# Will this change to a Trainium2 kernel pass its check?

The kernel runs 3 model parts in a row (persimmon, moonl, qwen317) on the 8 cores of one Trainium2 chip. It is written with Tile and Bass and kept as a source tree under src/, which a build step joins into one file. The check builds it, runs it in the instruction-level simulator with the race detector on, and compares the outputs with a reference. The source before the change passes.

## The change

~~~diff
--- a/src/common/places.py
+++ b/src/common/places.py
@@ -5,7 +5,7 @@
 CONST = {
     "ident": _const(0, 256), "mask": _const(256, 256), "ones": _const(512, 256), "pick": _const(768, 32),
     "vec": _const(800, 480), "eps": (32 / 1024, 1280 / 1024, 1312 / 1024), "own16": _const(1344, 32), "own": _const(1376, 192),
-    "source": _const(9248, 64), "vec_rows": _const(1632, 256), "vec_raw": _const(1888, 256), "pick_i": _const(2848, 1152),
+    "source": _const(9248, 96), "vec_rows": _const(1632, 256), "vec_raw": _const(1888, 256), "pick_i": _const(2848, 1152),
     "stats": (160 / 1024, *((2144 + 160 * i) / 1024 for i in range(4))),
     "rows": _const(4000, 4096),
     "x_own": _const(8096, 4096),
@@ -49,7 +49,7 @@
     "q_h": (4, W + 31), "q_part": (1, W + 35), "q_arrived": (8, W + 36), "q_y2": (1, W + 44), "q_one": (0.125, W + 45),
     "q_qk": (1, W + 45.125), "q_u": (1, W + 46.125), "q_t": (1, W + 28), "q_sq2": (1, W + 29), "q_qkv": (0.75, W + 30),
     "q_qm": (1, A + 10), "q_p": (1, A + 11), "q_pT": (1, A + 12), "q_dot": (0.5, A + 13), "q_fresh": (0.0625, A + 13.5),
-    "q_mix": (0.125, A + 13.625),
+    "q_mix": (0.1875, A + 13.625),
 }
 PLACES = CONST | PERSIMMON | MOONL | QWEN
 
--- a/src/persimmon/ln2.py
+++ b/src/persimmon/ln2.py
@@ -29,6 +29,5 @@
         rows = norm(ctx, plan)
         own, ring = ctx.tile("h2", [P, c.KT * n], BF), Banks(ctx, "turn2", [5, 6])
         turn.with_gain(ctx, ring, rows, lambda k: own[:, k * n : k * n + n], "persimmon_g_m", "persimmon_b_m", step=2)
-        warm.pe(ctx, 7, values)
     plan.hg, plan.hg_arrived = gather_chunks(ctx, "ln2", "h2_all", own, n, CHUNKS)
 
--- a/src/qwen317/attention.py
+++ b/src/qwen317/attention.py
@@ -41,7 +41,7 @@
         for k in range(c.ST):
             nc.tensor.matmul(out[:, :, b], plan.v_past[:, b, k, :], by_head[:, k, b % c.GROUPS, :, b], start=False,
                              stop=b == c.BATCH - 1 and k == c.ST - 1)
-    plan.mix = ctx.tile("q_mix", [P, 3 * c.BATCH], BF)
-    nc.gpsimd.memset(plan.mix[:, c.PAIR :], 0.0)
-    evac.copy(ctx, plan.mix[:, : c.PAIR], out[:].rearrange("p d b -> p (d b)"))
+    plan.mix = ctx.tile("q_mix", [P, 5 * c.BATCH], BF)
+    nc.gpsimd.memset(plan.mix[:], 0.0)
+    evac.copy(ctx, plan.mix[:, 16:80].rearrange("p (d z b) -> p d z b", d=2, b=c.BATCH)[:, :, 0, :], out[:])
 
--- a/src/qwen317/loads.py
+++ b/src/qwen317/loads.py
@@ -31,7 +31,7 @@
         evac.copy(ctx, plan.kT[quarter // 2][:, at : at + 2, :], ps[:])
 def masks(ctx, plan):
     g = ctx.nc.gpsimd
-    plan.of_batch, plan.source = ctx.tile("of_batch", [P, c.BATCH, c.PAIR], BF), ctx.tile("source", [P, c.PAIR], BF)
+    plan.of_batch, plan.source = ctx.tile("of_batch", [P, c.BATCH, c.PAIR], BF), ctx.tile("source", [P, 3 * OWN], BF)
     plan.own_row, plan.head = ctx.tile("own_row", [P, c.PAIR], BF), ctx.tile("head", [P, 2], F32)
     def where(tile, pattern, base, row, op=ALU.is_equal, fill=0.0):
         g.affine_select(tile, tile, pattern=pattern, compare_op=op, fill=fill, base=base, channel_multiplier=row)
@@ -40,7 +40,7 @@
         where(plan.of_batch[:, :, 16 * d : 16 * d + 16], [[1, 16], [-1, 16]], 0, 0)
     g.memset(plan.source[:], 0.0)
     pid, rows = ctx.nc.sync.partition_id(), slice(OWN * c.SOURCE, OWN * c.SOURCE + OWN)
-    small(ctx, plan.source[64:80, :OWN], ctx.const.ident[rows, bass.ds(pid * OWN, OWN)], "sync")
+    small(ctx, plan.source[64:80, OWN : 2 * OWN], ctx.const.ident[rows, bass.ds(pid * OWN, OWN)], "sync")
     g.memset(plan.own_row[:], 0.0)
     by_four = plan.own_row[:].rearrange("p (d e f) -> p d e f", d=2, f=4)
     for n in range(c.GROUPS):
--- a/src/qwen317/out.py
+++ b/src/qwen317/out.py
@@ -3,28 +3,34 @@
 from src.common.types import BF, CORES, F32, P
 from src.qwen317 import config as c
 from src.qwen317.take import OWN
+HALF = 256
+def _quarters():
+    return [(a, half, slice(16 - 16 * half, 48 - 16 * half)) for half in range(2) for a in range(4)]
 def begin(ctx, plan, y1):
-    plan.part_ps = Banks(ctx, "q_o", [3]).next([P, 512], F32)
-    for a in range(4):
-        lo = 512 * a % c.BEFORE
-        ctx.nc.tensor.matmul(plan.part_ps[32 * a : 32 * a + 32, :], plan.source[OWN, :], y1[OWN, lo : lo + 512], start=True, stop=False)
+    plan.part_ps = Banks(ctx, "q_o", [3]).next([P, HALF], F32)
+    for a, half, window in _quarters():
+        lo = (512 * a + HALF * half) % c.BEFORE
+        ctx.nc.tensor.matmul(plan.part_ps[32 * a : 32 * a + 32, :], plan.source[OWN, window], y1[OWN, lo : lo + HALF],
+                             start=half == 0, stop=False)
 def send(ctx, plan):
     nc, ps = ctx.nc, plan.part_ps
     for d in range(2):
-        for a in range(4):
-            nc.tensor.matmul(ps[32 * a : 32 * a + 32, :], plan.mix[:, 16 * d : 16 * d + 32], plan.w_o[:, d, 512 * a : 512 * a + 512],
-                             start=False, stop=d == 1)
-    part = ctx.tile("q_part", [P, 512], BF)
+        for a, half, window in _quarters():
+            lo, at = 512 * a + HALF * half, window.start + 32 * d
+            nc.tensor.matmul(ps[32 * a : 32 * a + 32, :], plan.mix[:, at : at + 32], plan.w_o[:, d, lo : lo + HALF],
+                             start=False, stop=d == 1 and half == 1)
+    part = ctx.tile("q_part", [P, HALF], BF)
     nc.scalar.copy(part[:], ps[:])
-    plan.parts = ctx.tile("q_arrived", [P, CORES, 512], BF)
+    plan.parts = ctx.tile("q_arrived", [P, CORES, HALF], BF)
     exchange.gather(ctx, "out", plan.parts[:], part[:])
 def store(ctx, plan):
     nc = ctx.nc
-    y = Banks(ctx, "q_y2", [0]).next([P, 512], F32)
+    y = Banks(ctx, "q_y2", [0]).next([P, HALF], F32)
     for r in range(CORES):
         nc.tensor.matmul(y[:], ctx.const.ident[:], plan.parts[:, r, :], start=r == 0, stop=r == CORES - 1)
-    y2 = ctx.tile("q_y2", [P, 512], BF)
+    y2 = ctx.tile("q_y2", [P, HALF], BF)
     nc.vector.tensor_copy(y2[:], y[:])
-    for a in range(4):
-        (nc.sync, nc.scalar)[a % 2].dma_start(out=ctx.outs[2][:, 512 * a : 512 * a + 512], in_=y2[32 * a : 32 * a + 16, :])
+    for n, (a, half, _) in enumerate(_quarters()):
+        lo, row = 512 * a + HALF * half, 32 * a + 16 * half
+        (nc.sync, nc.scalar)[n % 2].dma_start(out=ctx.outs[2][:, lo : lo + HALF], in_=y2[row : row + 16, :])
 
--- a/src/schedule.py
+++ b/src/schedule.py
@@ -96,17 +96,17 @@
         m_down.tile(ctx, before, 1)
         take.send(ctx, plan)
         m_down.tile(ctx, before, 2)
-        m_down.tile(ctx, before, 3)
-        m_down.send(ctx, before, "m_down", (0, 1, 2, 3), ctx.trigger)
         turn_keys()
         out.begin(ctx, plan, before.y)
         take.copies(ctx, plan)
         ps = q_heads.project(ctx, plan)
         q_heads.norm_and_turn(ctx, plan, ps)
+        m_down.tile(ctx, before, 3)
+        m_down.send(ctx, before, "m_down", (0, 1, 2, 3), ctx.trigger)
+        s = q_attention.scores(ctx, plan)
+        q_attention.softmax(ctx, plan, s)
         m_down.collect(ctx, before, (0, 1, 2, 3), before.last_sums)
-        s = q_attention.scores(ctx, plan)
         exchange.publish(ctx, "1", 1, before.y, [(0, m.TILES)])
-        q_attention.softmax(ctx, plan, s)
         q_attention.mix(ctx, plan)
         out.send(ctx, plan)
         warm.pe(ctx, 14, plan.w_o[:, 0, :512])
~~~

## Review

The change moves the source tile's size, q_mix's size, the m_down tile 3 and send order, and removes a warm call. What do the places in src/common/places.py say about the neighbours of source and q_mix?

~~~text
$ cat -n src/common/places.py | sed -n '1,80p'
1	SBUF_KB = 207.5
2	W, A = 16.5, 145.0
3	def _const(byte, size):
4	    return (size / 1024, byte / 1024)
5	CONST = {
6	    "ident": _const(0, 256), "mask": _const(256, 256), "ones": _const(512, 256), "pick": _const(768, 32),
7	    "vec": _const(800, 480), "eps": (32 / 1024, 1280 / 1024, 1312 / 1024), "own16": _const(1344, 32), "own": _const(1376, 192),
8	    "source": _const(9248, 64), "vec_rows": _const(1632, 256), "vec_raw": _const(1888, 256), "pick_i": _const(2848, 1152),
9	    "stats": (160 / 1024, *((2144 + 160 * i) / 1024 for i in range(4))),
10	    "rows": _const(4000, 4096),
11	    "x_own": _const(8096, 4096),
12	    "q_raw": _const(8096, 1024), "own_row": _const(9120, 64), "head": _const(9184, 32), "head_block": _const(9216, 32),
13	    "table": _const(12192, 3072), "swing": _const(15264, 1536),
14	    "m_turn_k": _const(12192, 512), "m_turn_q": _const(12704, 512), "m_cs": _const(13216, 256),
15	    "q_table": _const(13472, 2048), "of_batch": _const(15520, 1024),
16	}
17	PERSIMMON = {
18	    "w_qk_in": (16, W + 24), "w_v_in": (8, W + 40), "w_qkv": (24, W),
19	    "w_o": (16, *(W + 24 + 16 * a for a in range(4))),
20	    "w_up": (16, *(W + 88.5 + 16 * m for m in range(2))),
21	    "w_down": (8, W, W + 8, W + 16, W + 120.5),
22	    "h": (24, A), "b_qkv": (1.5, A + 59.5), "bias": (1.5, W + 124.5), "moments": (1 / 32, A + 56.5), "first_moments": (1 / 32, A + 56.625, A + 56.6875), "all_moments": (1 / 4, A + 56.75), "x_mine": (4, A + 47), "b_col": (1, A + 57),
23	    "x": (4, *(W + 88.5 + 4 * i for i in range(6))), "n1": (4, *(W + 112.5 + 4 * i for i in range(3))),
24	    "qT": (6, A + 24), "kT": (3, A + 30), "v": (3, A + 33), "sq": (2, A + 36), "qn": (2, A + 38, A + 40), "turned": (1, A + 42, A + 43),
25	    "tmp": (2, A + 44), "p": (1.5, A + 47, A + 48.5, A + 50), "pT": (1.5, A + 51.5, A + 53, A + 54.5),
26	    "one": (1 / 32, *(A + 56 + i / 32 for i in range(16))), "mix_out": (3, A + 56.5), "mix_in": (3, A + 59.5),
27	    "cs": (0.5, A + 46), "gains": (0.5, A + 46.5),
28	    "x1": (8, A + 24), "n2": (4, A + 32), "h2": (3, A + 36), "h2_all": (9, A, A + 3, A + 9, A + 15),
29	    "hid": (12, A + 39), "relu": (1.5, A + 51, A + 52.5, A + 54), "y0": (4, A + 51),
30	    "part": (6, A + 56, A + 32), "arrived": (6, *(A + 6 * a for a in range(4))),
31	}
32	MOONL = {
33	    "m_w_q": (54, W + 24), "m_w_kv": (10.5, W + 78),
34	    "m_w_lift": (18, W + 88.5), "m_w_kT": (9, W + 106.5),
35	    "m_w_o": (12, W, W + 12, A + 39),
36	    "m_w_gu": (24, W + 24), "m_w_down": (12, W + 48),
37	    "m_n1": (3, W + 115.5), "m_h": (2, W + 118.5), "m_lat_own": (1, W + 120.5), "m_lat": (5, A), "m_latT": (5, A + 5),
38	    "m_qT": (2, A + 10), "m_rot": (1.5, A + 12), "m_t1": (3, A + 13.5), "m_t2": (3, W + 121.5), "m_rotT": (1, W + 124.5),
39	    "m_qL": (5.75, A + 32), "m_p": (1.25, A + 56, A + 57.25, A + 58.5), "m_pT": (2, A + 18, A + 20), "m_mixL": (5.75, A + 24),
40	    "m_mixT": (2, A + 30), "m_one": (1 / 32, *(A + 55 + i / 32 for i in range(16))), "m_sq": (1, A + 38),
41	    "m_x3": (6, A + 32), "m_n3": (3, A + 39), "m_h3": (2, A + 42), "m_h3_all": (7.5, W + 88.5, W + 91, W + 96),
42	    "m_hid": (5, A + 44), "m_th": (1.25, A + 10, A + 11.25), "m_gate": (1.25, A + 12.5, A + 13.75),
43	    "m_part": (3, A + 55, A + 58, W + 103.5, W + 88.5), "m_arrived": (3, A, A + 3, A + 6, A + 16, A + 19), "m_y1": (3, W + 116),
44	}
45	QWEN = {
46	    "k_past": (4, A + 10, W + 106.5, W + 84, W + 110.5), "v_past": (16, W),
47	    "q_kT": (8, W + 16, A + 24), "q_w_qkv": (16, W + 60), "q_w_o": (8, W + 76),
48	    "q_sums": (1 / 32, A + 61), "q_sq": (1, A + 22.5), "q_n": (4, W + 119), "q_hT_own": (0.5, W + 123), "q_hT": (4, W + 24),
49	    "q_h": (4, W + 31), "q_part": (1, W + 35), "q_arrived": (8, W + 36), "q_y2": (1, W + 44), "q_one": (0.125, W + 45),
50	    "q_qk": (1, W + 45.125), "q_u": (1, W + 46.125), "q_t": (1, W + 28), "q_sq2": (1, W + 29), "q_qkv": (0.75, W + 30),
51	    "q_qm": (1, A + 10), "q_p": (1, A + 11), "q_pT": (1, A + 12), "q_dot": (0.5, A + 13), "q_fresh": (0.0625, A + 13.5),
52	    "q_mix": (0.125, A + 13.625),
53	}
54	PLACES = CONST | PERSIMMON | MOONL | QWEN
~~~

The source tile now ends at byte 9344 (9248 plus 96), inside x_own (8096 to 12192). The place of q_mix now ends at A+13.8125 and its tile of 160 bytes at A+13.78125, both past A+13.75 where the second m_gate slot starts, and also lies in k_past A+10 to A+14 and in m_t1. The hazards are a gate overlap, the PSUM banks of the moved tile 3 and queue order. What order does src/schedule.py give?

~~~text
$ cat -n src/schedule.py | sed -n '45,124p'
45	    q_loads.tables(ctx, later)
46	    finish = down.run(ctx, plan, lambda a: moonl_begins(ctx, plan, after, a), lambda a: load_ahead(ctx, plan, after, a))
47	    ctx.stage()
48	    return finish, later
49	def load_ahead(ctx, before, plan, a):
50	    if a:
51	        ctx.stream.hold(before.sent[a])
52	        m_loads.o(ctx, plan, a - 1)
53	    if a == 1:
54	        m_loads.turn_lift(ctx, plan)
55	def moonl_begins(ctx, before, plan, a):
56	    plan.y0 = before.y
57	    if a < latent.CHUNKS:
58	        latent.squares(ctx, plan, a)
59	    if a == latent.CHUNKS - 1:
60	        latent.norm(ctx, plan)
61	def moonl(ctx, plan, after, finish_before):
62	    latent.turn_own(ctx, plan)
63	    latent.project(ctx, plan)
64	    with ctx.tc.manual_schedule(engines={mybir.EngineType.PE}):
65	        query.run(ctx, plan, lambda: latent.turn_all(ctx, plan))
66	        finish_before()
67	    ctx.stream.hold(plan.lat_arrived)
68	    keys = [q_loads.keys(ctx, quarter) for quarter in range(4)]
69	    m_loads.mlp(ctx, plan)
70	    q_loads.weights(ctx, after)
71	    m_attention.run(ctx, plan)
72	    m_attention.lift(ctx, plan)
73	    ctx.stage()
74	    m_oproj.run(ctx, plan)
75	    ctx.stage()
76	    ring = Banks(ctx, "kT", [2, 3])
77	    for quarter in (0, 1):
78	        q_loads.turn_keys(ctx, after, quarter, keys[quarter], ring)
79	    ctx.stage()
80	    q_loads.gain(ctx, after)
81	    ctx.stream.hold(plan.hg_arrived)
82	    q_loads.values(ctx, after)
83	    m_up.run(ctx, plan)
84	    exchange.publish(ctx, "0", 0, plan.y0, [(0, p.TILES)], plan.hg_arrived)
85	    ctx.stage()
86	    return lambda: [q_loads.turn_keys(ctx, after, quarter, keys[quarter], Banks(ctx, "kT", [5, 7])) for quarter in (2, 3)]
87	def moonl_ends_and_qwen(ctx, before, plan, turn_keys):
88	    ctx.const.log_and_exp(ctx)
89	    m_down.begin(ctx, before)
90	    with ctx.tc.manual_schedule(engines=ENGINES):
91	        m_down.tile(ctx, before, m_down.FIRST)
92	        m_down.send(ctx, before, "m_first", (m_down.FIRST,))
93	        m_down.tile(ctx, before, 0)
94	        m_down.collect(ctx, before, (m_down.FIRST,), before.sums, lambda a: take.squares(ctx, plan, before.y, a))
95	        take.normed(ctx, plan, before.y)
96	        m_down.tile(ctx, before, 1)
97	        take.send(ctx, plan)
98	        m_down.tile(ctx, before, 2)
99	        m_down.tile(ctx, before, 3)
100	        m_down.send(ctx, before, "m_down", (0, 1, 2, 3), ctx.trigger)
101	        turn_keys()
102	        out.begin(ctx, plan, before.y)
103	        take.copies(ctx, plan)
104	        ps = q_heads.project(ctx, plan)
105	        q_heads.norm_and_turn(ctx, plan, ps)
106	        m_down.collect(ctx, before, (0, 1, 2, 3), before.last_sums)
107	        s = q_attention.scores(ctx, plan)
108	        exchange.publish(ctx, "1", 1, before.y, [(0, m.TILES)])
109	        q_attention.softmax(ctx, plan, s)
110	        q_attention.mix(ctx, plan)
111	        out.send(ctx, plan)
112	        warm.pe(ctx, 14, plan.w_o[:, 0, :512])
113	        out.store(ctx, plan)
114	def run(ctx):
115	    first, second = Persimmon(), Moonl()
116	    finish, third = persimmon(ctx, first, second)
117	    turn_keys = moonl(ctx, second, third, finish)
118	    moonl_ends_and_qwen(ctx, second, third, turn_keys)
~~~

Lines 90 to 113 of src/schedule.py run under manual_schedule, with m_down.send formerly before turn_keys. Which banks, semaphores and buffers do tile, send and collect of src/moonl/down.py use?

~~~text
$ cat -n src/moonl/down.py | sed -n '1,40p'
1	from src.common import order, sums
2	from src.common.arena import Banks
3	from src.common.exchange import Exchange
4	from src.common.pipeline import Pipeline
5	from src.common.types import ALU, BF, F32, OWN, P
6	from src.moonl import config as c
7	FIRST = c.TILES - 1
8	def begin(ctx, plan):
9	    plan.arrived = {i: ctx.tile("m_arrived", [P, c.WIDTH], BF) for i in range(c.TILES)}
10	    plan.y, plan.parts = ctx.tile("m_y1", [c.MY_TOKENS, c.WIDTH], BF), {}
11	    plan.pipe, plan.ring, plan.sums = Pipeline(ctx, "m_down"), Banks(ctx, "m_down", (0, 1, 2)), Banks(ctx, "m_sum", [6])
12	    plan.last_sums = Banks(ctx, "m_sums", [6, 1, 2])
13	def tile(ctx, plan, i):
14	    nc, part = ctx.nc, ctx.tile("m_part", [P, c.WIDTH], BF)
15	    banks = [plan.ring.next([P, 512], F32) for _ in range(c.WIDTH // 512)]
16	    with plan.pipe.section() as s:
17	        for a, y in enumerate(banks):
18	            cols = slice(512 * a, 512 * a + 512)
19	            for k in range(c.HT):
20	                last = nc.tensor.matmul(y[:], plan.hid[:, k, i].rearrange("p r j -> p (r j)"), plan.w_down[:, k, cols],
21	                                        start=k == 0, stop=k == c.HT - 1)
22	            engine = ("act", "dve")[(a + i) % 2]
23	            s.wait(engine, "full", s.add("full", last))
24	            s.add(engine, nc.scalar.mul(part[:, cols], y[:], 0.5) if engine == "act" else nc.vector.tensor_scalar_mul(part[:, cols], y[:], 0.5))
25	        s.finish([plan.hid, plan.w_down], "full")
26	        s.finish([part, *banks], "act", "dve")
27	    plan.parts[i] = part
28	def send(ctx, plan, stream, tiles, behind=None):
29	    with Exchange(ctx, [plan.arrived[i][:] for i in tiles], stream) as ex:
30	        for i in tiles:
31	            ex.scatter(plan.arrived[i][:], plan.parts[i][:], "R (S j) f -> S (R j) f", j=OWN)
32	            if behind is not None:
33	                order.behind(ctx, ex.trigger, behind, "the decode layer's rows go first")
34	def collect(ctx, plan, tiles, ring, done=lambda a: None):
35	    n, lo, hi = c.MY_TOKENS, 32 * (OWN * min(tiles) // 32), OWN * (max(tiles) + 1)
36	    for a in range(0, c.WIDTH, 512):
37	        y = ring.next([n, 512], F32)
38	        sums.groups(ctx, y, lambda i: plan.arrived[i][:, a : a + 512], tiles, False)
39	        ctx.nc.vector.tensor_tensor(plan.y[lo:hi, a : a + 512], y[lo:hi, :], plan.x3[lo:hi, a : a + 512], ALU.add)
40	        done(a // 512)
~~~

The schedule named q_attention scores, softmax and mix. Which banks and tiles does src/qwen317/attention.py use in each?

~~~text
$ cat -n src/qwen317/attention.py | sed -n '1,46p'
1	from src.common import evac
2	from src.common.arena import Banks
3	from src.common.types import ACT, ALU, AX, BF, F32, P
4	from src.qwen317 import config as c
5	def scores(ctx, plan):
6	    nc, one = ctx.nc, plan.one
7	    ps = Banks(ctx, "q_qT", [5]).next([P, c.ROWS], BF)
8	    nc.tensor.transpose(ps[:], plan.qkv[:, 0, :], ctx.const.ident[:])
9	    qm = ctx.tile("q_qm", [P, c.BATCH, c.PAIR], BF)
10	    nc.vector.tensor_tensor(qm[:], ps[:, : c.PAIR].unsqueeze(1).broadcast_to([P, c.BATCH, c.PAIR]), plan.of_batch[:], ALU.mult)
11	    s = Banks(ctx, "q_s", [4]).next([c.ROWS, c.PAST], F32)
12	    for b in range(c.BATCH):
13	        g = b % c.GROUPS
14	        nc.tensor.matmul(s[32 * g : 32 * g + 32, :], qm[:, b, :], plan.kT[b // 8][:, b % 8, :], start=b < c.GROUPS,
15	                         stop=b >= c.BATCH - c.GROUPS)
16	    dot = ctx.tile("q_dot", [c.ROWS, c.HEAD], F32)
17	    nc.vector.tensor_tensor(dot[:], plan.qkv[:, 0, :], plan.qkv[:, 1, :], ALU.mult)
18	    nc.vector.reduce_sum(one[:, 12:13], dot[:], axis=AX.X)
19	    return s
20	def softmax(ctx, plan, s):
21	    nc, one = ctx.nc, plan.one
22	    plan.p, plan.fresh = ctx.tile("q_p", [c.ROWS, c.PAST], BF), ctx.tile("q_fresh", [c.ROWS, c.PAIR], BF)
23	    nc.vector.reduce_max(one[:, 13:14], s[:], axis=AX.X)
24	    nc.vector.tensor_scalar(one[:, 14:15], one[:, 13:14], one[:, 12:13], -1.0, ALU.max, ALU.mult)
25	    nc.scalar.activation(plan.p[:], s[:], ACT.Exp, bias=one[:, 14:15], scale=1.0, accum_out=one[:, 15:16])
26	    nc.scalar.activation(one[:, 16:17], one[:, 12:13], ACT.Exp, bias=one[:, 14:15], scale=1.0)
27	    nc.vector.tensor_tensor(one[:, 17:18], one[:, 15:16], one[:, 16:17], ALU.add)
28	    nc.vector.reciprocal(one[:, 18:19], one[:, 17:18])
29	    nc.vector.tensor_scalar_mul(plan.p[:], plan.p[:], one[:, 18:19])
30	    nc.vector.tensor_scalar(plan.fresh[:], plan.own_row[:], one[:, 16:17], one[:, 18:19], ALU.mult, ALU.mult)
31	def mix(ctx, plan):
32	    nc = ctx.nc
33	    ps, pT = Banks(ctx, "q_pT", [7]).next([P, c.ST, c.ROWS], BF), ctx.tile("q_pT", [P, c.ST, c.ROWS], BF)
34	    for k in range(c.ST):
35	        nc.tensor.transpose(ps[:, k, :], plan.p[:, 128 * k : 128 * k + 128], ctx.const.ident[:])
36	    evac.copy(ctx, pT[:], ps[:])
37	    out = Banks(ctx, "q_mix", [5]).next([P, 2, c.BATCH], F32)
38	    nc.tensor.matmul(out[:].rearrange("p d b -> p (d b)"), plan.qkv[:, 2, :], plan.fresh[:], start=True, stop=False)
39	    by_head = pT[:].rearrange("p k (g d b) -> p k g d b", g=c.GROUPS, d=2)
40	    for b in range(c.BATCH):
41	        for k in range(c.ST):
42	            nc.tensor.matmul(out[:, :, b], plan.v_past[:, b, k, :], by_head[:, k, b % c.GROUPS, :, b], start=False,
43	                             stop=b == c.BATCH - 1 and k == c.ST - 1)
44	    plan.mix = ctx.tile("q_mix", [P, 3 * c.BATCH], BF)
45	    nc.gpsimd.memset(plan.mix[:, c.PAIR :], 0.0)
46	    evac.copy(ctx, plan.mix[:, : c.PAIR], out[:].rearrange("p d b -> p (d b)"))
~~~

The diff puts q_heads.project and norm_and_turn ahead of tile 3. Which banks do they take in src/qwen317/heads.py?

~~~text
$ cat -n src/qwen317/heads.py | sed -n '1,27p'
1	from src.common import norms
2	from src.common.arena import Banks
3	from src.common.types import ACT, ALU, BF, F32
4	from src.qwen317 import config as c
5	def project(ctx, plan):
6	    ps = Banks(ctx, "q_qkv", [4]).next([c.ROWS, 4, c.HEAD], F32)
7	    for k in range(c.KT):
8	        ctx.nc.tensor.matmul(ps[:], plan.h[:, k, :], plan.w_qkv[:, k, :], start=k == 0, stop=k == c.KT - 1)
9	    return ps
10	def norm_and_turn(ctx, plan, ps):
11	    nc = ctx.nc
12	    one = plan.one = ctx.tile("q_one", [c.ROWS, 32], F32)
13	    qk, u, t, sq = (ctx.tile(name, [c.ROWS, 2, c.HEAD], F32) for name in ("q_qk", "q_u", "q_t", "q_sq2"))
14	    plan.qkv = ctx.tile("q_qkv", [c.ROWS, 3, c.HEAD], BF)
15	    nc.vector.tensor_scalar_mul(u[:, 0, :], ps[:, 1, :], plan.head[:, 1:2])
16	    nc.vector.scalar_tensor_tensor(qk[:, 0, :], ps[:, 0, :], plan.head[:, 0:1], u[:, 0, :], ALU.mult, ALU.add)
17	    nc.scalar.copy(qk[:, 1, :], ps[:, 2, :])
18	    for n in range(2):
19	        nc.scalar.activation(sq[:, n, :], qk[:, n, :], ACT.Square, accum_out=one[:, n : n + 1])
20	    norms.inverse_root(ctx, one[:, 2:4], one[:, 0:2], c.EPS, 1.0 / c.HEAD)
21	    nc.scalar.copy(plan.qkv[:, 2, :], ps[:, 3, :])
22	    nc.vector.tensor_tensor(u[:], qk[:], plan.table[:, :, 0, :], ALU.mult)
23	    for lo, other in ((0, 64), (64, 0)):
24	        nc.vector.tensor_tensor(t[:, :, lo : lo + 64], qk[:, :, other : other + 64], plan.table[:, :, 1, lo : lo + 64], ALU.mult)
25	    nc.vector.tensor_tensor(u[:], u[:], t[:], ALU.add)
26	    for n in range(2):
27	        nc.vector.tensor_scalar_mul(plan.qkv[:, n, :], u[:, n, :], one[:, 2 + n : 3 + n])
~~~

The diff puts take.copies ahead of the moved send. Which banks and tiles does src/qwen317/take.py hold, and what is OWN?

~~~text
$ cat -n src/qwen317/take.py | sed -n '1,32p'
1	from src.common import exchange, norms
2	from src.common.arena import Banks
3	from src.common.types import ACT, ALU, BF, CORES, F32, P
4	from src.qwen317 import config as c
5	OWN = slice(64, 80)
6	def squares(ctx, plan, y1, a):
7	    if a == 0:
8	        plan.sums = ctx.tile("q_sums", [P, 8], F32)
9	    sq = ctx.tile("q_sq", [P, 512], BF)
10	    ctx.nc.scalar.activation(sq[OWN, :], y1[OWN, 512 * a : 512 * a + 512], ACT.Square, accum_out=plan.sums[OWN, a : a + 1])
11	def normed(ctx, plan, y1):
12	    nc, s = ctx.nc, plan.sums
13	    nc.vector.scalar_tensor_tensor(s[OWN, 3:4], s[OWN, 0:1], 2.0, s[OWN, 1:2], ALU.mult, ALU.add)
14	    nc.vector.tensor_tensor(s[OWN, 4:5], s[OWN, 3:4], s[OWN, 2:3], ALU.add)
15	    norms.inverse_root(ctx, s[OWN, 5:6], s[OWN, 4:5], c.EPS, 1.0 / c.WIDTH, OWN)
16	    n = plan.n = ctx.tile("q_n", [P, c.WIDTH], BF)
17	    nc.vector.tensor_scalar_mul(n[OWN, : c.BEFORE], y1[OWN, :], s[OWN, 5:6])
18	    nc.vector.tensor_copy(n[OWN, c.BEFORE :], n[OWN, : c.WIDTH - c.BEFORE])
19	def send(ctx, plan):
20	    nc = ctx.nc
21	    spread, ps = plan.n[OWN, :].rearrange("t (p k) -> t k p", k=c.KT), Banks(ctx, "q_hT", [7]).next([P, c.KT, c.BATCH], BF)
22	    for k in range(c.KT):
23	        nc.tensor.transpose(ps[:, k, :], spread[:, k, :], ctx.const.ident[OWN, OWN])
24	    own, plan.hT = ctx.tile("q_hT_own", [P, c.KT * c.BATCH], BF), ctx.tile("q_hT", [P, CORES, c.KT * c.BATCH], BF)
25	    nc.vector.tensor_copy(own[:], ps[:].rearrange("p k b -> p (k b)"))
26	    plan.arrived = exchange.gather(ctx, "take", plan.hT[:], own[:])
27	def copies(ctx, plan):
28	    plan.h = ctx.tile("q_h", [P, c.KT, c.ROWS], BF)
29	    got = plan.hT[:, c.SOURCE, :].rearrange("p (k b) -> p k b", b=c.BATCH)
30	    for lo, engine in ((0, ctx.nc.vector.tensor_copy), (8, ctx.nc.scalar.copy)):
31	        out = plan.h[:, lo : lo + 8, :].rearrange("p k (r b) -> p k r b", b=c.BATCH)
32	        engine(out, got[:, lo : lo + 8, :].unsqueeze(2).broadcast_to([P, 8, c.ROWS // c.BATCH, c.BATCH]))
~~~

The source tile and the keys of the cache come from src/qwen317/loads.py. What do its lines show of these and the other tiles?

~~~text
$ cat -n src/qwen317/loads.py | sed -n '1,72p'
1	import concourse.bass as bass
2	from src.common import evac
3	from src.common.arena import Banks
4	from src.common.stream import small
5	from src.common.types import ALU, BF, F32, OWN, P
6	from src.qwen317 import config as c
7	def weights(ctx, plan):
8	    plan.w_qkv = ctx.tile("q_w_qkv", [P, c.KT, 512], BF)
9	    plan.w_o = ctx.tile("q_w_o", [P, c.HEADS_A_KEY, c.WIDTH], BF)
10	    ctx.stream.load(plan.w_qkv, *((plan.w_qkv[:, :, lo:hi], ctx.ins[f"qwen317_w_{name}"].rearrange("(p k) c -> p k c", p=P))
11	                                  for name, lo, hi in (("q", 0, 256), ("k", 256, 384), ("v", 384, 512))))
12	    ctx.stream.rows(plan.w_o, ctx.ins["qwen317_w_o"], order="(k p) c -> p k c")
13	def cache(ctx, name):
14	    return ctx.ins[f"qwen317_{name}_past"].rearrange("b h (p s) e -> p b (h s) e", s=c.ST)
15	def values(ctx, plan):
16	    plan.v_past = ctx.tile("v_past", [P, c.BATCH, c.ST, c.HEAD], BF)
17	    ctx.stream.load(plan.v_past, *((plan.v_past[:, b : b + 8], cache(ctx, "v")[:, b : b + 8]) for b in (0, 8)))
18	def keys(ctx, quarter):
19	    k_past = ctx.tile("k_past", [P, 4, c.ST, c.HEAD], BF)
20	    ctx.stream.load(k_past, (k_past[:], cache(ctx, "k")[:, 4 * quarter : 4 * quarter + 4]))
21	    return k_past
22	def turn_keys(ctx, plan, quarter, k_past, ring):
23	    if quarter == 0:
24	        plan.kT = [ctx.tile("q_kT", [P, 8, c.PAST], BF) for _ in range(2)]
25	    for b in range(0, 4, 2):
26	        ps = ring.next([P, 2, c.PAST], BF)
27	        for a in range(2):
28	            for s in range(c.ST):
29	                ctx.nc.tensor.transpose(ps[:, a, 128 * s : 128 * s + 128], k_past[:, b + a, s, :], ctx.const.ident[:])
30	        at = 4 * (quarter % 2) + b
31	        evac.copy(ctx, plan.kT[quarter // 2][:, at : at + 2, :], ps[:])
32	def masks(ctx, plan):
33	    g = ctx.nc.gpsimd
34	    plan.of_batch, plan.source = ctx.tile("of_batch", [P, c.BATCH, c.PAIR], BF), ctx.tile("source", [P, c.PAIR], BF)
35	    plan.own_row, plan.head = ctx.tile("own_row", [P, c.PAIR], BF), ctx.tile("head", [P, 2], F32)
36	    def where(tile, pattern, base, row, op=ALU.is_equal, fill=0.0):
37	        g.affine_select(tile, tile, pattern=pattern, compare_op=op, fill=fill, base=base, channel_multiplier=row)
38	    g.memset(plan.of_batch[:], 1.0)
39	    for d in range(c.HEADS_A_KEY):
40	        where(plan.of_batch[:, :, 16 * d : 16 * d + 16], [[1, 16], [-1, 16]], 0, 0)
41	    g.memset(plan.source[:], 0.0)
42	    pid, rows = ctx.nc.sync.partition_id(), slice(OWN * c.SOURCE, OWN * c.SOURCE + OWN)
43	    small(ctx, plan.source[64:80, :OWN], ctx.const.ident[rows, bass.ds(pid * OWN, OWN)], "sync")
44	    g.memset(plan.own_row[:], 0.0)
45	    by_four = plan.own_row[:].rearrange("p (d e f) -> p d e f", d=2, f=4)
46	    for n in range(c.GROUPS):
47	        where(by_four[:, :, :, n], [[-16, 2], [-4, 4]], -33 * n, 1, ALU.not_equal, 1.0)
48	    g.memset(plan.head[:], 0.0)
49	    for n in range(c.ROWS // 16):
50	        block = ctx.tile("head_block", [P, 1], F32)
51	        g.memset(block[:], 1.0)
52	        where(block[:], [[0, 1]], -16 * n, 1, ALU.is_ge)
53	        where(block[:], [[0, 1]], 16 * n + 15, -1, ALU.is_ge)
54	        g.tensor_tensor(plan.head[:, n % 2 : n % 2 + 1], plan.head[:, n % 2 : n % 2 + 1], block[:], ALU.add)
55	def tables(ctx, plan):
56	    nc = ctx.nc
57	    plan.table = ctx.tile("q_table", [c.ROWS, 2, 2, c.HEAD], F32)
58	    raw = ctx.tile("q_raw", [c.ROWS, 4, c.HEAD], BF)
59	    for n, name in enumerate(("cos", "sin")):
60	        for half in range(2):
61	            small(ctx, raw[:, n, 64 * half : 64 * half + 64], ctx.ins[f"qwen317_{name}"].broadcast_to([c.ROWS, 64]), "gpsimd")
62	    for n, name in enumerate(("g_qn", "g_kn")):
63	        small(ctx, raw[:, 2 + n, :], ctx.ins[f"qwen317_{name}"].unsqueeze(0).broadcast_to([c.ROWS, c.HEAD]), "gpsimd")
64	    for n, factor in enumerate((c.SCALE, 1.0)):
65	        nc.vector.scalar_tensor_tensor(plan.table[:, n, 0, :], raw[:, 0, :], factor, raw[:, 2 + n, :], ALU.mult, ALU.mult)
66	        for half in range(2):
67	            lo, other = 64 * half, 64 - 64 * half
68	            nc.vector.scalar_tensor_tensor(plan.table[:, n, 1, lo : lo + 64], raw[:, 1, lo : lo + 64], factor * (2 * half - 1),
69	                                           raw[:, 2 + n, other : other + 64], ALU.mult, ALU.mult)
70	def gain(ctx, plan):
71	    for k in range(c.KT):
72	        ctx.nc.vector.tensor_scalar_mul(plan.w_qkv[:, k, :], plan.w_qkv[:, k, :], ctx.const.col("qwen317_g_a", k))
~~~

Constants of Qwen and Moonl decide widths. What values do the config files hold for PAIR, BATCH, BEFORE, SOURCE and TILES?

~~~text
$ grep -rnE '^(  )*[A-Z][A-Z0-9_, ]* = ' src
src/qwen317/config.py:1:BATCH, WIDTH, HEAD, PAST, HEADS_A_KEY = 16, 2048, 128, 512, 2
src/qwen317/config.py:2:BEFORE = 1536
src/qwen317/config.py:3:EPS = 1e-6
src/qwen317/config.py:4:SCALE = 0.088388348
src/qwen317/config.py:5:KT = WIDTH // 128
src/qwen317/config.py:6:ST = PAST // 128
src/qwen317/config.py:7:GROUPS = 4
src/qwen317/config.py:8:PAIR = HEADS_A_KEY * BATCH
src/qwen317/config.py:9:ROWS = GROUPS * PAIR
src/qwen317/config.py:10:SOURCE = 7
src/qwen317/config.py:11:EIGHT = ("core_a", "core_b", "hbm")
src/qwen317/config.py:12:SHARDS = {
src/qwen317/take.py:5:OWN = slice(64, 80)
src/moonl/latent.py:5:CHUNKS = c.WIDTH // 512
src/moonl/down.py:7:FIRST = c.TILES - 1
src/moonl/config.py:2:TOKENS, WIDTH, HEADS, NOPE, ROT, LAT, HIDDEN = 640, 1536, 12, 128, 64, 384, 4096
src/moonl/config.py:3:HEAD_Q = NOPE + ROT
src/moonl/config.py:4:EPS = 1e-6
src/moonl/config.py:5:SCALE = 0.093819419
src/moonl/config.py:6:TILES = TOKENS // 128
src/moonl/config.py:7:KT = WIDTH // 128
src/moonl/config.py:8:LT = LAT // 128
src/moonl/config.py:9:PAIRS = HEADS // 2
src/moonl/config.py:10:MY_TOKENS = TILES * OWN
src/moonl/config.py:11:ROWS = PAIRS * OWN
src/moonl/config.py:12:MY_HIDDEN = HIDDEN // CORES
src/moonl/config.py:13:HT = MY_HIDDEN // 128
src/moonl/config.py:14:EIGHT = ("core_a", "core_b", "hbm")
src/moonl/config.py:15:SHARDS = {"moonl_w_gate": (None, EIGHT), "moonl_w_up": (None, EIGHT), "moonl_w_down": (EIGHT, None)}
src/moonl/up.py:5:RING, SLOTS = 6, 2
src/moonl/attention.py:6:ORDER = (4, 3, 2, 1, 0)
src/moonl/attention.py:7:BEHIND = 2
src/moonl/oproj.py:7:CHUNKS = (2, 4, 6)
src/common/warm.py:3:BANK = 7
src/common/arena.py:3:KB = 1024
src/common/arena.py:4:BANK = 2 * KB
src/common/arena.py:5:SIZE = {"bfloat16": 2, "float32": 4}
src/common/stream.py:3:RING = 10
src/common/consts.py:4:FIRST = [("persimmon_g_a", 16), ("persimmon_b_a", 16)]
src/common/consts.py:5:LATER = [("persimmon_g_m", 16), ("persimmon_b_m", 16), ("moonl_g_a", 12), ("moonl_g_m", 12), ("qwen317_g_a", 16)]
(89 lines in all)
~~~

Read lines show tile 3 on banks 0 to 2; the code now ahead of it takes 5, 7, 3 and 4. Still open are the manual semaphores of the sections. How does src/common/pipeline.py gate tiles and count?

~~~text
$ cat -n src/common/pipeline.py | sed -n '1,29p'
1	ENGINE = {"act": "scalar", "dve": "vector"}
2	class Pipeline:
3	    def __init__(self, ctx, name, counters=("full", "act", "dve")):
4	        self.ctx, self.name, self.sections = ctx, name, 0
5	        self.sem = {c: ctx.tc.alloc_semaphore(f"{name}_{c}") for c in counters}
6	    def section(self):
7	        self.sections += 1
8	        return Section(self)
9	class Section:
10	    def __init__(self, pipe):
11	        self.nc, self.sem, self.done = pipe.ctx.nc, pipe.sem, {}
12	        self.count = dict.fromkeys(pipe.sem, 0)
13	        self.guard = pipe.ctx.tc.tile_critical(name=f"{pipe.name}_{pipe.sections}", done=self.done)
14	    def __enter__(self):
15	        self.guard.__enter__()
16	        return self
17	    def __exit__(self, *error):
18	        return self.guard.__exit__(*error)
19	    def add(self, counter, instruction):
20	        instruction.then_inc(self.sem[counter], 1)
21	        self.count[counter] += 1
22	        return self.count[counter]
23	    def wait(self, engine, counter, count):
24	        if count > 0:
25	            getattr(self.nc, ENGINE.get(engine, engine)).wait_ge(self.sem[counter], count)
26	    def finish(self, tiles, *counters):
27	        for c in counters:
28	            if self.count[c]:
29	                self.done.setdefault((self.sem[c], self.count[c]), []).extend(tiles)
~~~

The placement table put the second m_gate slot at A+13.75, now under the end of q_mix. How does src/moonl/up.py free the gate tiles?

~~~text
$ cat -n src/moonl/up.py | sed -n '1,49p'
1	from src.common.arena import Banks
2	from src.common.pipeline import Pipeline
3	from src.common.types import ACT, ALU, BF, CORES, F32, OWN, P
4	from src.moonl import config as c
5	RING, SLOTS = 6, 2
6	def run(ctx, plan):
7	    nc, n = ctx.nc, c.MY_TOKENS
8	    plan.hid = ctx.tile("m_hid", [P, c.HT, c.TILES, CORES, OWN], BF)
9	    ring = Banks(ctx, "m_gu", range(2, 2 + RING))
10	    banks = [ring.next([P, 4, n], F32) for _ in range(RING)]
11	    ths, gates = ([ctx.tile(name, [P, 4, n], F32) for _ in range(SLOTS)] for name in ("m_th", "m_gate"))
12	    with Pipeline(ctx, "m_up", ("full", "act", "mid", "dve")).section() as s:
13	        begun = 0
14	        for m in range(c.HT):
15	            ys = {}
16	            for half in range(2):
17	                for part in range(2):
18	                    s.wait("tensor", "dve", (begun - RING) // 2 + 1)
19	                    ys[half, part] = banks[begun % RING]
20	                    begun += 1
21	            step = 1 if m == 0 else len(plan.hg)
22	            for first in range(0, len(plan.hg), step):
23	                for (half, part), y in ys.items():
24	                    for lo, hi, h in plan.hg[first : first + step]:
25	                        h4 = h[:].rearrange("p r (k t) -> p r k t", t=n)
26	                        for k in range(lo, hi):
27	                            last = nc.tensor.matmul(y[:], plan.w_gu[:, part, k, 128 * m : 128 * m + 128],
28	                                                    h4[:, 4 * half : 4 * half + 4, k - lo, :], start=k == 0, stop=k == c.KT - 1)
29	                    if hi == c.KT:
30	                        full = s.add("full", last)
31	                        _finish(ctx, plan, s, m, half, part, y, full, ths, gates)
32	        s.finish([plan.w_gu, *(h for _, _, h in plan.hg)], "full")
33	        s.finish([plan.hid, *banks, *ths, *gates], "dve")
34	def _finish(ctx, plan, s, m, half, part, y, full, ths, gates):
35	    nc, pair = ctx.nc, s.count["dve"]
36	    th, gate = ths[pair % SLOTS], gates[pair % SLOTS]
37	    if part == 0:
38	        s.wait("act", "full", full)
39	        s.wait("act", "dve", pair - SLOTS + 1)
40	        s.wait("dve", "act", s.add("act", nc.scalar.activation(th[:], y[:], ACT.Tanh, scale=0.5)))
41	        s.add("mid", nc.vector.scalar_tensor_tensor(gate[:], th[:], 1.0, y[:], ALU.add, ALU.mult))
42	        return
43	    out = plan.hid[:, m, :, 4 * half : 4 * half + 4, :].rearrange("p i r j -> p r i j")
44	    g4, u4 = (t.rearrange("p r (i j) -> p r i j", j=OWN) for t in (gate[:], y[:]))
45	    s.wait("dve", "full", full)
46	    s.wait("dve", "mid", s.count["mid"])
47	    for a in range(4):
48	        last = nc.vector.tensor_tensor(out[:, a], g4[:, a], u4[:, a], ALU.mult)
49	    s.add("dve", last)
~~~

Both gate tiles end with the same dve count in src/moonl/up.py, line 33. Which lines of docs cover critical sections and manual order?

~~~text
$ grep -rnE 'manual_schedule|tile_critical.*(clear|semaphore|wait)|shared_outs|wait_inc.*(Pool|gpsimd|engine)|prepare|trigger.*order' docs
(library or docs, not printed)
~~~

The grep pointed to docs/trainium-docs/programming-models/02-tile.md lines 118 to 194. What do these lines say of a section with done=?

~~~text
$ cat -n docs/trainium-docs/programming-models/02-tile.md | sed -n '116,195p'
(library or docs, not printed)
~~~

Lines 116 to 195 of 02-tile.md say that sections with done= can share a listed semaphore: its values count from each section's entry, and the increments that a core makes itself are held back while the count of the section before is short, unlike those from other cores. The m_down sections list full, act and dve, which only their own core adds to, so the moved tile 3 counts on from tile 2.

## Verdict

1. The change packs the output partial into 256 columns, moves m_down tile 3 and its send behind norm_and_turn, puts scores and softmax before collect, and drops a warm call.
2. Layout: the identity sits at source columns 16 to 31. Window 16:48 gives half 0 in rows 0 to 15, window 0:32 gives half 1 in rows 16 to 31. The mix blocks at columns 16 and 48, zeros elsewhere, do the same. Each region starts at half 0 and stops at d=1, half 1. The store reads row 32a+16*half.
3. Memory: source ends at byte 9344, above head_block and inside x_own, which it overlapped before. q_mix reaches into the second m_gate slot; up.py line 33 finishes both gates at one dve count, and Tile waits on it.
4. Banks: tile 3 uses 0 to 2; the code now ahead uses 5, 7, 3, 4. Collect uses 6, 1, 2; scores use 5, 4.
5. SBUF: q_h, q_qk, q_u, q_t, q_sq2 and q_qkv miss m_hid and m_w_down; q_qm, q_p, q_pT and q_dot miss m_arrived.
6. Semaphores: full, act and dve of m_down are listed in done= and raised by their own core, so their increments are held back while the count of the section before is still short. The diff leaves the collectives in the same written sequence.
7. Deadlock weighs most: nothing moved ahead of tile 3 or collect reads their results. Pool's scheduled order was not seen, so that part is only likely safe.

Forecast: passes.

## The check

~~~text
tile_stack_persimmon_moonl_qwen317.py: 45 modules, 1609 lines
Relative error of output 0 in the simulator: 3.826e-03
Relative error of output 1 in the simulator: 5.262e-03
Relative error of output 2 in the simulator: 5.652e-03
1 passed
~~~

## What the pass rests on

The check printed 1 passed, with output 2 at 5.652e-03, so layout and order held. The moved tile 3 now allocates its banks while part_ps of out.begin is live in bank 3, so its ring of banks 0, 1, 2 carries weight. What does the check print if that ring holds bank 3 in place of bank 2?

The bank choice (0, 1, 2) in src/moonl/down.py line 11 keeps tile 3 apart from part_ps, which out.begin opens in bank 3 and out.send fills after mix. In the old order tile 3 came ahead of begin, so bank 3 was free. With ring (0, 1, 3), tile 3 needs bank 3 before part_ps is finished, while out.send comes later on PE under manual_schedule and needs mix. The build should find that tile 3 waits for a slot freed only behind it: a deadlock from Tile's scheduler.

~~~diff
--- a/src/moonl/down.py
+++ b/src/moonl/down.py
@@ -8,7 +8,7 @@
 def begin(ctx, plan):
     plan.arrived = {i: ctx.tile("m_arrived", [P, c.WIDTH], BF) for i in range(c.TILES)}
     plan.y, plan.parts = ctx.tile("m_y1", [c.MY_TOKENS, c.WIDTH], BF), {}
-    plan.pipe, plan.ring, plan.sums = Pipeline(ctx, "m_down"), Banks(ctx, "m_down", (0, 1, 2)), Banks(ctx, "m_sum", [6])
+    plan.pipe, plan.ring, plan.sums = Pipeline(ctx, "m_down"), Banks(ctx, "m_down", (0, 1, 3)), Banks(ctx, "m_sum", [6])
     plan.last_sums = Banks(ctx, "m_sums", [6, 1, 2])
 def tile(ctx, plan, i):
     nc, part = ctx.nc, ctx.tile("m_part", [P, c.WIDTH], BF)
~~~

Likely a deadlock at the build: Tile's scheduler should report that an m_down bank waits for a tile slot held by q_o in bank 3, whose last reader in out.send stands behind tile 3; no simulator run should start.

~~~text
tile_stack_persimmon_moonl_qwen317.py: 45 modules, 1609 lines
E   concourse.bass_interp.DeadlockException: Deadlock detected!
E   Tile m_down_4181 (needed by I-4993, InstRemoteWaitInc from src/common/pipeline.py:15) is waiting for a slot of tag 'm_down_550' of pool 'banks' (bufs=1); live tiles on the bytes of that tag's free slots: q_o_4129.
E   If tiles on the same bytes must be live at the same time, give one of them other bytes, for example with offset= or a larger ring window.
Core 0 deadlocked waiting for tile slot m_down_4181 (space=PSUM, bytes=262144, tag=Some("m_down_550_banks_98")) in I-4993
(cores stuck: [0]; every core's waits and its program are in check.log)
1 failed
~~~

## Why

The changed kernel passed. In src/schedule.py, m_down tile 3 now stands behind out.begin, which opens the q_o tile part_ps in bank 3; out.send fills and copies it later. The ring in src/moonl/down.py, line 11, holds banks 0, 1 and 2, so tile 3 shares no bank with part_ps. With the ring at (0, 1, 3), Tile's scheduler stopped the build: an m_down tile waited for a slot while q_o was live on its bytes. The runs do not isolate the source and q_mix windows, the later collect or the removed warm call, and none tried bank 3 in the old order. With the m_down ring in banks 0 to 2, the kernel held with tile 3 ahead of out.begin or behind it; with banks 0, 1 and 3 and tile 3 behind, the build deadlocked.

Read before the verdict: src/common/places.py:1-80, src/schedule.py:45-124, src/moonl/down.py:1-40, src/qwen317/attention.py:1-46, src/qwen317/heads.py:1-27, src/qwen317/take.py:1-32, src/qwen317/loads.py:1-72, src/common/pipeline.py:1-29, src/moonl/up.py:1-49, docs/trainium-docs/programming-models/02-tile.md:116-195.
